# Will this change to a Trainium2 kernel pass its check?

The kernel runs 4 model parts in a row (aimv2, gmlpb, mamba370, rnnt) on the 8 cores of one Trainium2 chip. It is written with Tile and Bass and kept as a source tree under src/, which a build step joins into one file. The check builds it, runs it in the instruction-level simulator with the race detector on, and compares the outputs with a reference. The source before the change passes.

## The change

~~~diff
--- a/src/aimv2/attention.py
+++ b/src/aimv2/attention.py
@@ -10,7 +10,7 @@
 from src.common.pe import warm
 from src.common.section import behind, finished, section
 from src.gmlpb import offset
-from src.gmlpb.position import Turn, pad, permute
+from src.gmlpb.position import Turn, permute
 WEIGHTS = {1: "k", 2: "q", 3: "v"}
 FRONT = ("SQ0", "SQ1", "RT0", "SC0", "RT1", "T0", "SC1", "T1", "D0", "SQ2", "Wk", "D1", "RT2", "SC2", "k0a", "SQ3", "T2", "Wq", "RT3", "Ek0a",
          "D2", "q0a", "SC3", "SQ5", "T3", "Eq0a", "SQ4", "D3", "RT4", "SQ6", "SC4", "k0b", "SC5", "Ek0b", "T4", "SQ7", "q0b", "SQ8", "D4", "T5",
@@ -71,8 +71,6 @@
         k.pool.hold(nc.tensor)
         consts.rest(k)
         k.pool.hold(nc.gpsimd)
-        padded = pad(k, nc.gpsimd, k.pool, "recv2")
-        k.pool.hold(nc.gpsimd)
         permute(k, range(4, 8))
         permuted = k.pool.n
         s.need(nc.gpsimd, "SC9")
@@ -111,7 +109,6 @@
         finished(k, "wposT", *turned[2:])
         finished(k, "send1a", s.at["PD1"])
         finished(k, "send1b", s.at["PD2"])
-        finished(k, "recv2", (k.pool, padded))
         finished(k, ["rows", "cols", "urows", "ucols"], (vector_lane, rows), (k.dve, columns))
         finished(k, ["brows", "blhs", "spread", "h0"], (vector_lane, rows), (k.act, spread), (k.pe, counts[3]))
         finished(k, ["xo_0", "xo_1"], (own_lane, own))
--- a/src/aimv2/dense.py
+++ b/src/aimv2/dense.py
@@ -3,11 +3,12 @@
 from src.aimv2.project import Own
 from src.common import vectors
 from src.common.dims import ACT, GELU, LN_EXP, SILU
-from src.common.section import finished, section
+from src.common.section import behind as ending, finished, section
 from src.gmlpb import dense_in
 from src.gmlpb.loads import constants
-from src.gmlpb.position import Turn, pad
+from src.gmlpb.position import Turn
 from src.mamba370 import weights
+EARLY = 3
 ISSUE = {1: "down01", 2: "win1", 4: "win2", 5: "down10"}
 def dense(k):
     nc = k.nc
@@ -34,8 +35,6 @@
         for _ in range(2):
             copied = turn.copy(nc.scalar, k.act)
         def behind(g):
-            if g == 0:
-                pad(k, nc.vector, k.dve, "wposT")
             if g in ISSUE:
                 k.stream.issue(ISSUE[g])
             if g == 1:
@@ -47,6 +46,7 @@
         k.act(nc.scalar.activation(k["hf"][:], k["spread"][:, vectors.A_LOG], ACT.Exp))
         copied[0].hold(nc.tensor, copied[1])
         k.dve.hold(nc.tensor, ready[-2])
+        weights.tap_diagonals(k)
         pieces = [(k.bank[6], slice(0, 384)), (k.bank[4], slice(384, 512))]
         counts = [first_sums(k, 0, bank, cols=cols, late=(gate_up.GROUPS[-1][0], ready[-1])) for bank, cols in pieces]
         k.io[0].hold(nc.tensor, rows)
@@ -66,14 +66,19 @@
         counts = dense_in.first_half(k, banks)
         k.act.hold(nc.tensor, done[1])
         turn.tiles(seconds[0:2], 2)
-        sums = gate_up.later(k, 0, (k.bank[6], k.bank[4]))
+        pairs = (k.bank[6], k.bank[4]), seconds[0:2]
+        sums = gate_up.later(k, 0, pairs[0])
+        k.pe.hold(nc.sync, sums[1])
+        k.stream.issue("wout1")
         gelued = list(dense_in.gelu_first(k, counts, banks))
         for _ in range(2):
             turned = turn.copy(nc.vector, k.dve)
-        end = gate_up.later_out(k, 0, (k.bank[6], k.bank[4]), sums)
+        turned[0].hold(nc.tensor, turned[1])
+        gate_up.later(k, 1, pairs[1], 0, EARLY)
+        end = gate_up.later_out(k, 0, pairs[0], sums)
         finished(k, "wposT", turned)
         for b, c in zip((0, 3, 1, 2), [done[2], *gelued]):
             finished(k, f"bank{b}", (k.act, c))
-        finished(k, ["bank4", "bank6"], (k.dve, end))
-        finished(k, ["bank5", "bank7"], turned)
+        finished(k, ["bank4", "bank6", "hid"], (k.dve, end))
+        ending(k)
 
--- a/src/aimv2/gate_up.py
+++ b/src/aimv2/gate_up.py
@@ -31,8 +31,10 @@
     return counts
 def ahead(k, g, pair):
     _sums(k, pair, AHEAD[g], LAST, OWN, False)
-def later(k, g, pair):
-    return _sums(k, pair, LATER[g], LAST, D)
+def later(k, g, pair, lo=0, hi=None):
+    f0, cnt = LATER[g]
+    hi = cnt if hi is None else hi
+    return _sums(k, [p[:, D * lo:] for p in pair], (f0 + lo, hi - lo), LAST, D)
 def _tokens(g, bank):
     return bank[:, 0:D * LATER[g][1]].rearrange("p (i t) -> p i t", t=D)
 def later_tanh(k, g, bank, count):
--- a/src/gmlpb/config.py
+++ b/src/gmlpb/config.py
@@ -1,6 +1,7 @@
 T, DIM, HALF, OURS = 768, 512, 1536, 192
 TILES = 12
 U_GROUPS = [(0, 5), (5, 5), (10, 2)]
+RUN, RUNS = 16, 6
 def features(t):
     return [(OURS * t, 128)] if t < 8 else [(2 * OURS * (t - 8) + 128 + OURS * i, 64) for i in range(2)]
 def parts(q):
--- a/src/gmlpb/dense_out.py
+++ b/src/gmlpb/dense_out.py
@@ -3,16 +3,17 @@
 from src.common.dims import ABC, ALU, LN_EXP
 from src.common.pe import Feed, warm
 from src.common.section import behind, finished, section
+from src.gmlpb.spatial import FIRST
 from src.mamba370.own import norm_in, turned
 from src.rnnt import drive, loop
 def dense_out(k):
     nc, pe, dve = k.nc, k.pe, k.dve
     with section(k, "gmlpb_out"):
         nc.scalar.preload_act_table_set(LN_EXP)
-        prod, y = k["prod"], k["y1"]
+        prod, y, out = k["prod"], k["y1"], k.bank[4]
         u, row = k["uT"], slice(96, 97)
         k.stream.ready(nc.tensor, "wout0", "wout1")
-        nc.tensor.matmul(k.bank[5][0:ABC, :], k["ones"][row, 0:ABC], k["brow"][row, 0:512], start=True, stop=False)
+        nc.tensor.matmul(out[0:ABC, :], k["ones"][row, 0:ABC], k["brow"][row, 0:512], start=True, stop=False)
         for g in range(3):
             tiles = slice(4 * g, 4 * g + 4)
             if g < 2:
@@ -25,34 +26,34 @@
                 dve.hold(nc.sync)
                 k.stream.issue("down11")
             for t in range(4 * g, 4 * g + 4):
-                mm = nc.tensor.matmul(k.bank[5][0:ABC, :], prod[:, t, :], k[f"wout{t // 6}"][:, t % 6, :], start=False, stop=t == 11)
+                mm = nc.tensor.matmul(out[0:ABC, :], prod[:, t, :], k[f"wout{t // 6}"][:, t % 6, :], start=False, stop=t == 11)
         c = pe(mm)
-        multiplied = gate_up.later_mul(k, 1, (k.bank[0], k.bank[3]))
-        finished(k, "hid", (dve, multiplied))
         for h in range(2):
             k.stream.release(f"wout{h}", pe, c)
         pe.hold(nc.vector, c)
-        added = dve(nc.vector.tensor_tensor(y[:], k.bank[5][0:ABC, :], k["y0_0"][:, 0:512], ALU.add))
+        added = dve(nc.vector.tensor_tensor(y[:], out[0:ABC, :], k["y0_0"][:, 0:512], ALU.add))
         finished(k, "y1", (dve, added))
         k.first.take(5)
-        dve.hold(nc.tensor, multiplied)
-        rest = Feed(rest_sums(k, k.bank[0], 0, 4))
-        rest.take()
-        sent = norm_in(k, added, k.bank[6])
+        sent = norm_in(k, added, k.bank[0])
         finished(k, "send4", (dve, sent))
         copied = turned(k, added, k.bank[1])
         finished(k, "y1T", (k.act, copied))
+        multiplied = gate_up.later_mul(k, 1, (k.bank[5], k.bank[7]))
+        finished(k, "hid", (dve, multiplied))
         k.first.drain()
         summed = pe.n
-        first_part(k, k.bank[7], summed)
+        dve.hold(nc.vector, multiplied)
+        first_part(k, k.bank[FIRST], summed)
         loop.first(k, k.bank[3])
         drive.bias_columns(k)
+        dve.hold(nc.tensor, multiplied)
+        rest = Feed(rest_sums(k, k.bank[2], 0, 2))
         rest.drain()
         summed = pe.n
-        last = warm(k, k.bank[4], 2)
+        last = warm(k, k.bank[4], 1)
         k.pool(nc.gpsimd.memset(k["pre"][:, :, 0:4], 0.0))
-        rest_out(k, k.bank[0], summed, "x1_1")
-        finished(k, ["bank0", "bank1", "bank3", "bank5", "bank6", "bank7"], (pe, summed), (dve, dve.n), (k.act, copied))
+        rest_out(k, k.bank[2], summed, "x1_1")
+        finished(k, [f"bank{b}" for b in (0, 1, 2, 3, 5, FIRST, 7)], (pe, summed), (dve, dve.n), (k.act, copied))
         finished(k, "bank4", (pe, last))
         behind(k)
 
--- a/src/gmlpb/plan.py
+++ b/src/gmlpb/plan.py
@@ -1,13 +1,13 @@
 from src.common.arena import CONST, EXTRA, RECV
 from src.common.arena import WORK as W
 from src.common.dims import ABC, BF16, CORES, F32
-from src.gmlpb.config import DIM, HALF, T, TILES
+from src.gmlpb.config import DIM, HALF, OURS, RUN, RUNS, T, TILES
 WPP = [W + 12352, W + 13888, W + 16640, W + 18176, *(EXTRA + 1536 * i for i in range(4))]
 PLAN = {
-    **{f"wpp{i}": (WPP[i], [ABC, CORES, ABC], BF16) for i in range(8)},
+    **{f"wpp{i}": (WPP[i], [ABC, RUNS, CORES * RUN], BF16) for i in range(8)},
     "y1": (W + 15552, [ABC, DIM], BF16),
-    "wposT": (W + 20480, [128, CORES, T], BF16),
-    "goff": (W + 41728, [128, 2, T], F32),
+    "wposT": (W + 20480, [128, RUNS, T], BF16),
+    "goff": (W + 29696, [128, 2, T], BF16),
     "wsum": (CONST + 4448, [ABC, CORES], F32),
     "wdiag": (W + 51200, [ABC + 1, CORES, ABC], BF16),
     "brow": (W + 47872, [128, HALF], BF16),
@@ -20,7 +20,7 @@
     "prod": (W + 55968, [128, TILES, ABC], BF16),
     "gvn": (W + 59040, [ABC, HALF], BF16),
     "uT": (W + 62112, [128, TILES, ABC], BF16),
-    "recv2": (RECV + 2560, [128, CORES, 192], BF16),
+    "recv2": (RECV + 2560, [128, RUNS, OURS], BF16),
     "recv3_0": (RECV + 5632, [128, CORES, ABC], BF16),
     "recv3_1": (RECV + 7168, [128, CORES, ABC], BF16),
 }
--- a/src/gmlpb/position.py
+++ b/src/gmlpb/position.py
@@ -1,15 +1,16 @@
-from src.common.dims import A, AB, ABC, BF16
-def pad(k, engine, lane, name):
-    return lane(engine.memset(k[name][ABC:128], 0.0))
+from src.common.dims import ABC, BF16
+from src.gmlpb.config import RUN, RUNS
 def permute(k, tiles):
-    g = k.nc.gpsimd
+    g, copy = k.nc.gpsimd, k.nc.gpsimd.tensor_copy
     for t in tiles:
         name = f"wp{t // 4}"
         k.stream.ready(g, name)
-        src, out = k[name][:, t % 4, :], k[f"wpp{t}"]
-        g.tensor_copy(out[:, :, 0:A].rearrange("p c (i j) -> p c i j", i=10), src[:, 0:480].rearrange("p (i c j) -> p c i j", i=10, c=8))
-        g.tensor_copy(out[:, :, A:AB], src[:, 480:512].rearrange("p (c r) -> p c r", c=8))
-        c = k.pool(g.tensor_copy(out[:, :, AB:ABC], src[:, 512:768].rearrange("p (c r) -> p c r", c=8)))
+        src, out = k[name][:, t % 4, :], k[f"wpp{t}"][:].rearrange("p q (c t) -> p q c t", t=RUN)
+        last = src[:, 512:768].rearrange("p (c r) -> p c r", c=8)
+        copy(out[:, :, :, 0:10], src[:, 0:480].rearrange("p (i c j) -> p j c i", i=10, c=8))
+        copy(out[:, 0:4, :, 10], src[:, 480:512].rearrange("p (c r) -> p r c", c=8))
+        copy(out[:, 4:6, :, 10], last[:, :, 0:2].rearrange("p c r -> p r c"))
+        c = k.pool(copy(out[:, :, :, 11:16], last[:, :, 2:32].rearrange("p c (t q) -> p q c t", q=RUNS)))
         if t % 4 == 3:
             k.stream.release(name, k.pool, c)
 class Turn:
@@ -18,14 +19,14 @@
     def tiles(self, banks, first):
         k = self.k
         for t, bank in enumerate(banks, first):
-            ps = bank[:].bitcast(BF16)[0:ABC, 0:768].rearrange("p (c t) -> p c t", c=8)
-            for c in range(8):
-                last = k.nc.tensor.transpose(ps[:, c], k[f"wpp{t}"][:, c, :], k["ident"][0:ABC, 0:ABC])
+            ps = bank[:].bitcast(BF16)[:, 0:RUNS * ABC].rearrange("p (q t) -> p q t", q=RUNS)
+            for q in range(RUNS):
+                last = k.nc.tensor.transpose(ps[:, q], k[f"wpp{t}"][:, q, :], k["ident"][0:ABC, 0:ABC])
             self.open.append((t, ps, k.pe(last)))
     def copy(self, engine, lane):
         k = self.k
         t, ps, count = self.open.pop(0)
         k.pe.hold(engine, count)
         copy = engine.copy if engine is k.nc.scalar else engine.tensor_copy
-        return lane, lane(copy(k["wposT"][0:ABC, :, ABC * t:ABC * t + ABC], ps))
+        return lane, lane(copy(k["wposT"][:, :, ABC * t:ABC * t + ABC], ps))
 
--- a/src/gmlpb/spatial.py
+++ b/src/gmlpb/spatial.py
@@ -1,41 +1,35 @@
 from src.aimv2 import gate_up
+from src.aimv2.dense import EARLY
 from src.aimv2.down import first_pieces
 from src.common.dims import ALU
 from src.common.pe import Feed
 from src.common.section import behind, finished, section
-from src.gmlpb.config import parts
-from src.mamba370.weights import tap_diagonals
+from src.gmlpb.config import RUNS, parts
 BANKS = (0, 3, 1, 2)
+FIRST = 6
 def spatial(k):
     nc, pe = k.nc, k.pe
     with section(k, "gmlpb_spatial"):
         recv, wposT = k["recv2"], k["wposT"]
-        copied, started = [], False
+        copied = []
         for q in range(2):
             for th in range(2):
                 ps = k.bank[BANKS[2 * q + th]]
-                for c in range(8):
+                for r in range(RUNS):
                     for rows, cols in parts(q):
-                        mm = nc.tensor.matmul(ps[rows, 0:384], recv[:, c, cols], wposT[:, c, 384 * th:384 * th + 384], start=c == 0, stop=c == 7)
-                    if not started:
-                        started = True
-                        pe.hold(nc.sync, pe(mm))
-                        k.stream.issue("wout1")
+                        mm = nc.tensor.matmul(ps[rows, 0:384], recv[:, r, cols], wposT[:, r, 384 * th:384 * th + 384], start=r == 0, stop=r == RUNS - 1)
                 pe.hold(nc.vector, pe(mm))
                 out, off = (t.rearrange("p (c t) -> p c t", c=4) for t in (ps[:, 0:384], k["goff"][:, q, 384 * th:384 * th + 384]))
                 copied.append((k.dve, k.dve(nc.vector.scalar_tensor_tensor(k[f"send3_{q}"][:, 4 * th:4 * th + 4, :], out, k["ucols"][:, 12 + q:13 + q], off, ALU.mult, ALU.add))))
         for q in range(2):
             finished(k, f"send3_{q}", copied[2 * q + 1])
-        for i in range(2, 4):
-            finished(k, f"bank{BANKS[i]}", copied[i])
+        for b, c in zip(BANKS, copied):
+            finished(k, f"bank{b}", c)
+        pair = (k.bank[5], k.bank[7])
+        sums = gate_up.later(k, 1, pair, EARLY)
+        gate_up.later_tanh(k, 1, pair[0], sums[0])
+        k.first = Feed(first_pieces(k, 1, k.bank[FIRST], 0, 16))
+        k.first.take(3)
+        finished(k, f"bank{FIRST}", (pe, sums[1]))
         behind(k)
-        k.dve.hold(nc.vector)
-        tap_diagonals(k)
-        k.dve.hold(nc.tensor, copied[1][1])
-        pair = (k.bank[0], k.bank[3])
-        sums = gate_up.later(k, 1, pair)
-        gate_up.later_tanh(k, 1, pair[0], sums[0])
-        k.first = Feed(first_pieces(k, 1, k.bank[7], 0, 16))
-        k.first.take(3)
-        finished(k, "bank7", (pe, sums[1]))
 
--- a/src/rnnt/last.py
+++ b/src/rnnt/last.py
@@ -5,11 +5,11 @@
 from src.mamba370 import own
 from src.rnnt import drive, loop, mlp
 LOADS = {0: "rup0", 2: "rup1", 3: "rdn0", 5: "rdn1"}
-REST = (1, 1, 1, 1, 1, 0, 0, 1, 1, 1)
+REST = (1, 1, 1, 1, 1, 0, 1, 1, 1, 1)
 def last(k):
     nc = k.nc
     with section(k, "last"):
-        rest = Feed(rest_sums(k, k.bank[0], 4, 22))
+        rest = Feed(rest_sums(k, k.bank[0], 2, 22))
         padded = k.pool(nc.gpsimd.memset(k["trC"][:], 0.0))
         gained = own.gained(k)
         read = first_out(k, 1, k.bank[0], count=0)
--- a/src/schedule.py
+++ b/src/schedule.py
@@ -2,8 +2,8 @@
 from src.aimv2.attention import attention
 from src.aimv2.dense import dense
 from src.common import exchange, outputs
-from src.common.dims import ABC
 from src.gmlpb import loads as gmlpb_loads
+from src.gmlpb.config import RUN
 from src.gmlpb.dense_out import dense_out
 from src.gmlpb.spatial import spatial
 from src.mamba370 import loads as mamba_loads
@@ -26,7 +26,7 @@
     turn = "R e S t -> S e R t"
     exchange.send(k, (k["recv1a"][:], k["send1a"][:], turn), (k["recv1b"][:], k["send1b"][:], turn))
     dense(k)
-    exchange.send(k, (k["recv2"][0:ABC], k["gvn"][:].rearrange("p (s f) -> p s f", s=8), "R t S f -> S t R f"))
+    exchange.send(k, (k["recv2"][:], k["gvn"][:].rearrange("p (s f) -> p s f", s=8), f"R (t q) S f -> S (R t) q f;t={RUN}"))
     spatial(k)
     exchange.send(k, *[(k[f"recv3_{q}"][:], k[f"send3_{q}"][:], "R f S t -> S f R t") for q in range(2)])
     dense_out(k)
~~~

## Review

The change moves goff to W + 29696 as BF16 and reshapes wposT and recv2. Which lines of src/ name goff, wposT, recv2 and wpp, and so who loads, writes and reads them?

~~~text
$ grep -rnE 'goff|wposT|recv2|wpp|"wout1"|tap_diagonals|"wdiag"' src
src/aimv2/dense.py:38:                pad(k, nc.vector, k.dve, "wposT")
src/aimv2/dense.py:74:        finished(k, "wposT", turned)
src/aimv2/attention.py:74:        padded = pad(k, nc.gpsimd, k.pool, "recv2")
src/aimv2/attention.py:109:        finished(k, "goff", *added[2:])
src/aimv2/attention.py:110:        finished(k, ["wsum", "wdiag", "prow"], (k.pe, counts[3]))
src/aimv2/attention.py:111:        finished(k, "wposT", *turned[2:])
src/aimv2/attention.py:114:        finished(k, "recv2", (k.pool, padded))
src/schedule.py:29:    exchange.send(k, (k["recv2"][0:ABC], k["gvn"][:].rearrange("p (s f) -> p s f", s=8), "R t S f -> S t R f"))
src/gmlpb/plan.py:7:    **{f"wpp{i}": (WPP[i], [ABC, CORES, ABC], BF16) for i in range(8)},
src/gmlpb/plan.py:9:    "wposT": (W + 20480, [128, CORES, T], BF16),
src/gmlpb/plan.py:10:    "goff": (W + 41728, [128, 2, T], F32),
src/gmlpb/plan.py:12:    "wdiag": (W + 51200, [ABC + 1, CORES, ABC], BF16),
src/gmlpb/plan.py:23:    "recv2": (RECV + 2560, [128, CORES, 192], BF16),
src/gmlpb/dense_out.py:14:        k.stream.ready(nc.tensor, "wout0", "wout1")
src/gmlpb/offset.py:10:    g, d, copy = k.nc.gpsimd, k["wdiag"], k.nc.gpsimd.tensor_copy
src/gmlpb/offset.py:23:        last = k.nc.tensor.matmul(bank[rows, 0:384], k["spread"][0:ABC + 1, B_S][:, cols], k["wdiag"][:, 4 * th:4 * th + 4, :], start=True, stop=True)
src/gmlpb/offset.py:29:    return lane, lane(copy(k["goff"][:, q, 384 * th:384 * th + 384], bank[:, 0:384]))
src/gmlpb/position.py:9:        src, out = k[name][:, t % 4, :], k[f"wpp{t}"]
src/gmlpb/position.py:23:                last = k.nc.tensor.transpose(ps[:, c], k[f"wpp{t}"][:, c, :], k["ident"][0:ABC, 0:ABC])
src/gmlpb/position.py:30:        return lane, lane(copy(k["wposT"][0:ABC, :, ABC * t:ABC * t + ABC], ps))
src/gmlpb/spatial.py:7:from src.mamba370.weights import tap_diagonals
src/gmlpb/spatial.py:12:        recv, wposT = k["recv2"], k["wposT"]
src/gmlpb/spatial.py:19:                        mm = nc.tensor.matmul(ps[rows, 0:384], recv[:, c, cols], wposT[:, c, 384 * th:384 * th + 384], start=c == 0, stop=c == 7)
src/gmlpb/spatial.py:23:                        k.stream.issue("wout1")
src/gmlpb/spatial.py:25:                out, off = (t.rearrange("p (c t) -> p c t", c=4) for t in (ps[:, 0:384], k["goff"][:, q, 384 * th:384 * th + 384]))
src/gmlpb/spatial.py:33:        tap_diagonals(k)
src/mamba370/weights.py:20:def tap_diagonals(k):
~~~

The grep shows goff written at src/gmlpb/offset.py line 29 and read at src/gmlpb/spatial.py line 25; tap_diagonals is at src/mamba370/weights.py line 20. goff now takes W + 29696 to 32768 (2 x 768 x 2 bytes). Who else in the mamba370 plan lies at WORK offsets?

~~~text
$ grep -rnE '\(?(W|WORK|EXTRA|RECV) \+ |^(WORK|EXTRA|CONST|RECV)|\(RECV,|\(EXTRA,|\(W,' src/mamba370/plan.py
6:    "dtap": (W + 41856, [128, 16, 128], BF16),
7:    "dskip": (W + 45952, [128, 2, 128], BF16),
8:    "hn": (W + 16896, [AB, 512], BF16),
9:    "mjunk": (W + 17920, [AB, 512], BF16),
10:    "send4": (W + 18944, [128, 4, AB], BF16),
11:    "mstats": (W + 64896, [128, 8], F32),
12:    "recv4": (RECV + 8704, [128, CORES, 4, AB], BF16),
13:    "mhT": (W + 20448, [128, 4, T], BF16),
14:    "pre": (W + 24544, [128, 4, 516], BF16),
15:    "u": (W + 28672, [128, 4, T], BF16),
16:    "zs": (W + 9728, [128, 2, T], BF16),
20:    "run3": (W + 47872, [12, T], BF16),
21:    "runc": (W + 51968, [128, 4, 4], F32),
22:    "dtc": (W + 52032, [128, 4, 4], F32),
23:    "vd": (W + 52096, [128, 4, 4, 64], BF16),
24:    "gt": (W + 54144, [128, 1280], BF16),
25:    "fd0": (W + 56704, [128, 1280], BF16),
26:    "fd1": (W + 16896, [128, 1280], BF16),
27:    "lt0": (W + 59264, [128, 1280], BF16),
28:    "lt1": (W + 61824, [128, 1280], BF16),
29:    "dg0": (W + 6144, [128, 4, 128], F32),
30:    "dg1": (W + 49920, [128, 4, 128], F32),
31:    "th0": (W, [128, T], BF16),
32:    "th1": (W + 1024, [128, T], BF16),
33:    "th2": (W + 2048, [128, T], BF16),
34:    "th3": (W + 3072, [128, T], BF16),
35:    "send5_0": (EXTRA + 6144, [128, CORES, AB], BF16),
36:    "send5_1": (EXTRA + 7168, [128, CORES, AB], BF16),
37:    "recv5_0": (RECV + 12800, [128, CORES, AB], BF16),
38:    "recv5_1": (RECV + 13824, [128, CORES, AB], BF16),
39:    "sendb_0": (W, [128, CORES, 2, AB], BF16),
40:    "sendb_1": (W + 2048, [128, CORES, 2, AB], BF16),
41:    "recvb_0": (RECV, [128, CORES, 2, AB], BF16),
42:    "recvb_1": (RECV + 2048, [128, CORES, 2, AB], BF16),
43:    "gfull": (W + 20480, [128, 2, CORES, AB], BF16),
44:    "mg": (W + 24576, [128, 2, CORES, AB], BF16),
45:    "sq": (W + 26624, [128, 2, CORES, AB], BF16),
46:    "y2": (W + 22528, [AB, DIM], BF16),
47:    "y1T": (W + 19712, [128, 4, AB], BF16),
48:    "mrs": (W + 6144, [128, AB], F32),
(43 lines in all)
~~~

What does src/mamba370/weights.py write in tap_diagonals, halves and fold, and on which engines?

~~~text
$ cat -n src/mamba370/weights.py | sed -n '1,60p'
1	from src.common.dims import ALU
2	from src.common.vectors import SKIP, column
3	def halves(k):
4	    taps = column(k, "taps", 16)
5	    k.dve.hold(k.nc.vector)
6	    k.dve(k.nc.vector.tensor_scalar(taps, taps, 0.5, None, ALU.mult))
7	    k.dve(k.nc.vector.tensor_scalar(k["ghalf"][:], column(k, "mamba370_g_a", 8)[:, 4:8], 0.5, None, ALU.mult))
8	def fold(k, part):
9	    nc, dve, wf, cols = k.nc, k.dve, k["wf"], column(k, "mamba370_g_a", 8)
10	    name, src, n = ("wpg", k["wpg"], 260) if part == 2 else ("wzv", k["wzv"][:, part], 256)
11	    k.stream.ready(nc.vector, name)
12	    lo, g, half = 256 * part, k["ghalf"][:] if part == 0 else cols[:, 4:8], (0.5, ALU.mult) if part == 0 else (None,)
13	    for kt in range(4):
14	        last = nc.vector.tensor_scalar(wf[:, kt, lo:lo + n], src[:, kt, 0:n], cols[:, kt:kt + 1], half[0], ALU.mult, *half[1:])
15	    dve(last)
16	    dve.hold(nc.vector)
17	    for kt in range(4):
18	        last = nc.vector.scalar_tensor_tensor(wf[:, kt, lo:lo + n], src[:, kt + 4, 0:n], g[:, kt:kt + 1], wf[:, kt, lo:lo + n], ALU.mult, ALU.add)
19	    k.stream.release(name, dve, dve(last), last=part > 0)
20	def tap_diagonals(k):
21	    nc = k.nc
22	    for j in range(16):
23	        last = nc.vector.tensor_scalar(k["dtap"][:, j, :], k["ident"][:], column(k, "taps", 16)[:, j:j + 1], None, ALU.mult)
24	    for f in range(2):
25	        last = nc.vector.tensor_scalar(k["dskip"][:, f, :], k["ident"][:], k["spread"][:, SKIP][:, f:f + 1], None, ALU.mult)
26	    k.dve(last)
~~~

dtap lies at W + 41856 to 45952 and dskip up to 46464, inside the old goff (41728 to 47872), free of the new goff. What does src/aimv2/gate_up.py read and write in later, with which weights and release?

~~~text
$ cat -n src/aimv2/gate_up.py | sed -n '1,80p'
1	from src.common.dims import ABC, ACT, ALU, D, OWN
2	from src.common.lanes import Ring
3	AHEAD = [(0, 3), (3, 3)]
4	WHOLE = [(6, 2), (8, 2), (10, 2)]
5	PART = [(12, 5), (17, 5)]
6	GROUPS = AHEAD + WHOLE + PART
7	LATER = PART
8	FIRST, LAST, ALL = (0, ABC), (ABC, D), (0, OWN)
9	def _weight(k, which, f):
10	    if f < 20:
11	        name = f"{('gate', 'up')[which]}{f // 4}"
12	        return name, k[name][:, :, 128 * (f % 4):128 * (f % 4) + 128]
13	    return "gu5", k["gu5"][:, which, :, 128 * (f - 20):128 * (f - 20) + 128]
14	def _sums(k, pair, tiles, tokens, width, free=True):
15	    (f0, cnt), (t0, n) = tiles, tokens
16	    for f in range(f0, f0 + cnt):
17	        counts = []
18	        for which in range(2):
19	            name, w = _weight(k, which, f)
20	            k.stream.ready(k.nc.tensor, name)
21	            at = width * (f - f0) + (t0 if width == OWN else 0)
22	            for kt in range(8):
23	                last = k.nc.tensor.matmul(pair[which][:, at:at + n], w[:, kt, :], k["h2T"][:, kt, t0:t0 + n], start=kt == 0, stop=kt == 7)
24	            if f == f0 + cnt - 1 or f % 4 == 3:
25	                counts.append(k.pe(last))
26	        if free and (f % 4 == 3 or f == 21):
27	            for m in ("gate", "up") if f < 20 else ():
28	                k.stream.release(f"{m}{f // 4}", k.pe, k.pe.n)
29	            if f == 21:
30	                k.stream.release("gu5", k.pe, k.pe.n)
31	    return counts
32	def ahead(k, g, pair):
33	    _sums(k, pair, AHEAD[g], LAST, OWN, False)
34	def later(k, g, pair):
35	    return _sums(k, pair, LATER[g], LAST, D)
36	def _tokens(g, bank):
37	    return bank[:, 0:D * LATER[g][1]].rearrange("p (i t) -> p i t", t=D)
38	def later_tanh(k, g, bank, count):
39	    k.pe.hold(k.nc.scalar, count)
40	    k.dve.hold(k.nc.scalar)
41	    return k.act(k.nc.scalar.activation(k["dth"][:, 0:LATER[g][1]], _tokens(g, bank), ACT.Tanh, scale=0.5))
42	def later_mul(k, g, pair, count=0):
43	    nc, (f0, cnt) = k.nc, LATER[g]
44	    part = k["dpart"][:, 0:cnt]
45	    k.dve(nc.vector.scalar_tensor_tensor(part, k["dth"][:, 0:cnt], 1.0, _tokens(g, pair[0]), ALU.add, ALU.mult))
46	    k.pe.hold(nc.vector, count)
47	    k.dve.hold(nc.vector)
48	    return k.dve(nc.vector.scalar_tensor_tensor(k["hid"][:, f0:f0 + cnt, ABC:OWN], part, 0.5, _tokens(g, pair[1]), ALU.mult, ALU.mult))
49	def later_out(k, g, pair, counts):
50	    k.act.hold(k.nc.vector, later_tanh(k, g, pair[0], counts[0]))
51	    return later_mul(k, g, pair, counts[1])
52	def gate_up(k, ready, behind):
53	    nc, act, dve, hid = k.nc, k.act, k.dve, k["hid"]
54	    banks = Ring([(k.bank[2 * i], k.bank[2 * i + 1]) for i in range(2)])
55	    for lane, c in ready:
56	        lane.hold(nc.tensor, c)
57	    sg_read = {}
58	    for g, (f0, cnt) in enumerate(GROUPS):
59	        pair = banks.take(nc.tensor)
60	        tokens, width = (FIRST, OWN) if g < 2 else (ALL, OWN) if g < 5 else (FIRST, ABC)
61	        read = _sums(k, pair, (f0, cnt), tokens, width, g < 5)
62	        sg = k[f"sg{g % 2}"][:].rearrange("p i t -> p (i t)")[:, 0:width * cnt].rearrange("p (i t) -> p i t", t=width)
63	        view = [p[:, 0:width * cnt].rearrange("p (i t) -> p i t", t=width) for p in pair]
64	        k.pe.hold(nc.scalar, read[0])
65	        if g >= 2:
66	            dve.hold(nc.scalar, sg_read[g - 2])
67	        c = act(nc.scalar.activation(sg, view[0], ACT.Silu))
68	        act.hold(nc.vector, c)
69	        k.pe.hold(nc.vector, read[1])
70	        sg_read[g] = dve(nc.vector.tensor_tensor(hid[:, f0:f0 + cnt, 0:width], sg, view[1], ALU.mult))
71	        banks.give((act, c), (dve, sg_read[g]))
72	        behind(g)
73	    return [sg_read[g] for g in range(len(GROUPS))]
~~~

Where is the weight stream's class with issue, ready, release, restart and take?

~~~text
$ grep -rnE 'def (issue|ready|release|restart|take|hold|need|drain|__getitem__|warm)\(' src
src/aimv2/down.py:38:def release(k, *pieces):
src/aimv2/norm.py:39:    def drain(self, i):
src/aimv2/scores.py:7:    def take(self, name, reader):
src/common/kit.py:7:    def __getitem__(self, b):
src/common/kit.py:31:    def __getitem__(self, name):
src/common/stream.py:13:    def restart(self):
src/common/stream.py:15:    def take(self, engine):
src/common/stream.py:25:    def issue(self, upto):
src/common/stream.py:34:    def ready(self, engine, *names):
src/common/stream.py:38:    def release(self, name, lane, count, last=True):
src/common/lanes.py:4:    def restart(self):
src/common/lanes.py:12:    def hold(self, engine, count=None):
src/common/lanes.py:21:    def take(self, *engines):
src/common/lanes.py:33:    def need(self, engine, *names):
src/common/lanes.py:39:    def take(self, engine, buffer, reader):
src/common/pe.py:23:    def take(self, n=1):
src/common/pe.py:34:    def drain(self):
src/common/pe.py:37:def warm(k, bank, n, columns=512):
~~~

Which WORK bytes do the other gmlpb tiles take next to goff and dtap?

~~~text
$ cat -n src/gmlpb/plan.py | sed -n '1,40p'
1	from src.common.arena import CONST, EXTRA, RECV
2	from src.common.arena import WORK as W
3	from src.common.dims import ABC, BF16, CORES, F32
4	from src.gmlpb.config import DIM, HALF, T, TILES
5	WPP = [W + 12352, W + 13888, W + 16640, W + 18176, *(EXTRA + 1536 * i for i in range(4))]
6	PLAN = {
7	    **{f"wpp{i}": (WPP[i], [ABC, CORES, ABC], BF16) for i in range(8)},
8	    "y1": (W + 15552, [ABC, DIM], BF16),
9	    "wposT": (W + 20480, [128, CORES, T], BF16),
10	    "goff": (W + 41728, [128, 2, T], F32),
11	    "wsum": (CONST + 4448, [ABC, CORES], F32),
12	    "wdiag": (W + 51200, [ABC + 1, CORES, ABC], BF16),
13	    "brow": (W + 47872, [128, HALF], BF16),
14	    "gxn": (W + 50976, [ABC, DIM], BF16),
15	    "ghT": (W + 52000, [128, 4, ABC], BF16),
16	    "gstats": (W + 52768, [ABC, 32], F32),
17	    "gv": (W + 52896, [ABC, HALF], BF16),
18	    "send3_0": (W + 52896, [128, CORES, ABC], BF16),
19	    "send3_1": (W + 54432, [128, CORES, ABC], BF16),
20	    "prod": (W + 55968, [128, TILES, ABC], BF16),
21	    "gvn": (W + 59040, [ABC, HALF], BF16),
22	    "uT": (W + 62112, [128, TILES, ABC], BF16),
23	    "recv2": (RECV + 2560, [128, CORES, 192], BF16),
24	    "recv3_0": (RECV + 5632, [128, CORES, ABC], BF16),
25	    "recv3_1": (RECV + 7168, [128, CORES, ABC], BF16),
26	}
~~~

Which tiles of the aimv2 plan lie in the dtap bytes or the new goff bytes?

~~~text
$ cat -n src/aimv2/plan.py | sed -n '1,70p'
1	from src.aimv2.config import DIM, T, TILES
2	from src.common.arena import CONST, EXTRA, RECV
3	from src.common.arena import WORK as W
4	from src.common.dims import ABC, BF16, D, F32, OWN
5	XN, PT = 4, 8
6	PLAN = {
7	    "hT": (W, [128, 8, T], BF16),
8	    "wqkv": (W + 20480, [128, 3, 8, 128], BF16),
9	    "qT": (W + 26624, [128, T], BF16),
10	    "kT": (W + 29184, [128, T], BF16),
11	    "v": (W + 31744, [128, 10, 132], BF16),
12	    "garows": (W + 34400, [128, 8], BF16),
13	    "ga": (W + 34400 + 256, [128, 8], F32),
14	    "stats1": (W + 34688, [128, 2, 16], F32),
15	    "junk": (W + 34816, [128, DIM], BF16),
16	    "squares": (W + 31744, [128, DIM], BF16),
17	    **{f"xn{i}": (W + 36864 + 2048 * i, [128, DIM], BF16) for i in range(XN)},
18	    **{f"xt{i}": (W + 45056 + 2048 * i, [128, DIM], BF16) for i in range(TILES)},
19	    **{f"pT{i}": (W + 38912 + 1024 * i, [128, 512], BF16) for i in range(PT)},
20	    "diag": (W + 47104, [128, 4, 128], BF16),
21	    "nmb0": (W + 48128, [128, 512], BF16),
22	    "nmb1": (W + 49152, [128, 512], BF16),
23	    "mixn": (W + 50176, [128, 4, 128], BF16),
24	    "send1a": (RECV + 14848, [128, 8, ABC], BF16),
25	    "send1b": (EXTRA + 6144, [128, 8, D], BF16),
26	    "mx": (CONST + 5216, [128, 10, 4], F32),
27	    "nm": (CONST + 5376, [128, 10], F32),
28	    "rinv": (CONST + 5440, [128, 12], F32),
29	    "recv1a": (RECV, [128, 8, ABC], BF16),
30	    "recv1b": (RECV + 1536, [128, 8, D], BF16),
31	    "x1_0": (W, [ABC, DIM], F32),
32	    "x1_1": (W + 4096, [128, 512], F32),
33	    "h2_0": (W + 6144, [ABC, DIM], BF16),
34	    "h2_1": (W + 8192, [128, 512], BF16),
35	    "h2T": (W + 9216, [128, 8, OWN], BF16),
36	    "y0_0": (W + 12352, [ABC, DIM], BF16),
37	    "y0_1": (W + 14400, [128, 512], BF16),
38	    "stats2": (W + 15424, [128, 16], F32),
39	    "hid": (W + 32768, [128, 22, OWN], BF16),
40	    "sg0": (W + 39808, [128, 3, OWN], BF16),
41	    "sg1": (W + 40768, [128, 3, OWN], BF16),
42	    "x1p": (W + 39808, [ABC, 512], F32),
43	    "dth": (W + 15488, [128, 5, D], BF16),
44	    "dpart": (W + 39808, [128, 5, D], F32),
45	    "xo_0": (W + 59136, [ABC, DIM], BF16),
46	    "xo_1": (W + 61184, [128, 512], BF16),
47	}
~~~

The stream and kit files are src/common/stream.py and src/common/kit.py. gate_up.py lines 41 to 45 write dth on Scalar and read it on Vector. dth starts at W + 15488 and y1 at W + 15552. Which widths do A, AB, ABC, D and OWN have?

~~~text
$ grep -rnE '^.*\b(A|AB|ABC|D|OWN|CORES)\b.*=' src/common/dims.py
4:CORES = 8
7:A, B, C, D = 60, 4, 32, 64
8:AB, ABC, OWN = A + B, A + B + C, A + B + C + D
10:    return t[0:480, 0:width].rearrange("(i c j) f -> c i j f", i=STEPS, c=CORES, j=SEQ)
~~~

D is 64, so dth takes 15488 to 16128 (5 x 64 x 2) and y1 15552 to 16576 (512 x 2): they share 576 bytes. How does src/common/kit.py hand out tiles that share bytes?

~~~text
$ cat -n src/common/kit.py | sed -n '1,60p'
1	from src.common.arena import Arena
2	from src.common.dims import BF16
3	from src.common.lanes import Lane
4	class Banks:
5	    def __init__(self, k):
6	        self.k = k
7	    def __getitem__(self, b):
8	        if isinstance(b, slice):
9	            return [self[i] for i in range(8)[b]]
10	        if self.k.used is not None:
11	            self.k.used[f"bank{b}"] = self.k.arena.bank[b]
12	        return self.k.arena.bank[b]
13	class Kit:
14	    def __init__(self, tc, ins, outs, plans):
15	        self.tc, self.nc = tc, tc.nc
16	        self.ins, self.outs = {n: t[:] for n, t in ins.items()}, [o[:] for o in outs]
17	        self.arena = Arena(tc.nc)
18	        self.bank = Banks(self)
19	        self.plan = {n: p for plan in plans for n, p in plan.items()}
20	        self.kept, self.used = {}, None
21	        self.core = tc.nc.sync.partition_id()
22	        self.pe, self.act, self.dve, self.pool = self.engine_lanes = [Lane(tc, n) for n in ("pe", "act", "dve", "pool")]
23	        self.io = [Lane(tc, f"io{i}") for i in range(16)]
24	        self.lanes = [*self.engine_lanes, *self.io]
25	        self.loose = set(self.io)
26	    def place(self, name, offset, shape, dtype=BF16):
27	        t = self.kept[name] = self.arena.place(name, offset, shape, dtype)
28	        if self.used is not None:
29	            self.used[name] = t
30	        return t
31	    def __getitem__(self, name):
32	        if name not in self.kept:
33	            return self.place(name, *self.plan[name])
34	        if self.used is not None:
35	            self.used[name] = self.kept[name]
36	        return self.kept[name]
~~~

kit.py places both at fixed offsets with no owner check. In which order does the source of src/gmlpb/dense_out.py run later_mul against the write of y1?

~~~text
$ cat -n src/gmlpb/dense_out.py | sed -n '1,62p'
1	from src.aimv2 import gate_up
2	from src.aimv2.down import first_part, rest_out, rest_sums
3	from src.common.dims import ABC, ALU, LN_EXP
4	from src.common.pe import Feed, warm
5	from src.common.section import behind, finished, section
6	from src.mamba370.own import norm_in, turned
7	from src.rnnt import drive, loop
8	def dense_out(k):
9	    nc, pe, dve = k.nc, k.pe, k.dve
10	    with section(k, "gmlpb_out"):
11	        nc.scalar.preload_act_table_set(LN_EXP)
12	        prod, y = k["prod"], k["y1"]
13	        u, row = k["uT"], slice(96, 97)
14	        k.stream.ready(nc.tensor, "wout0", "wout1")
15	        nc.tensor.matmul(k.bank[5][0:ABC, :], k["ones"][row, 0:ABC], k["brow"][row, 0:512], start=True, stop=False)
16	        for g in range(3):
17	            tiles = slice(4 * g, 4 * g + 4)
18	            if g < 2:
19	                dve.hold(nc.tensor, dve(nc.vector.tensor_tensor(prod[:, tiles], k["recv3_0"][:, tiles], u[:, tiles], ALU.mult)))
20	            else:
21	                for i in range(2):
22	                    half = slice(64 * i, 64 * i + 64)
23	                    dve.hold(nc.tensor, dve(nc.vector.tensor_tensor(prod[half, tiles], k["recv3_1"][half].rearrange("p (j i) t -> p i j t", i=2)[:, i], u[half, tiles], ALU.mult)))
24	            if g == 0:
25	                dve.hold(nc.sync)
26	                k.stream.issue("down11")
27	            for t in range(4 * g, 4 * g + 4):
28	                mm = nc.tensor.matmul(k.bank[5][0:ABC, :], prod[:, t, :], k[f"wout{t // 6}"][:, t % 6, :], start=False, stop=t == 11)
29	        c = pe(mm)
30	        multiplied = gate_up.later_mul(k, 1, (k.bank[0], k.bank[3]))
31	        finished(k, "hid", (dve, multiplied))
32	        for h in range(2):
33	            k.stream.release(f"wout{h}", pe, c)
34	        pe.hold(nc.vector, c)
35	        added = dve(nc.vector.tensor_tensor(y[:], k.bank[5][0:ABC, :], k["y0_0"][:, 0:512], ALU.add))
36	        finished(k, "y1", (dve, added))
37	        k.first.take(5)
38	        dve.hold(nc.tensor, multiplied)
39	        rest = Feed(rest_sums(k, k.bank[0], 0, 4))
40	        rest.take()
41	        sent = norm_in(k, added, k.bank[6])
42	        finished(k, "send4", (dve, sent))
43	        copied = turned(k, added, k.bank[1])
44	        finished(k, "y1T", (k.act, copied))
45	        k.first.drain()
46	        summed = pe.n
47	        first_part(k, k.bank[7], summed)
48	        loop.first(k, k.bank[3])
49	        drive.bias_columns(k)
50	        rest.drain()
51	        summed = pe.n
52	        last = warm(k, k.bank[4], 2)
53	        k.pool(nc.gpsimd.memset(k["pre"][:, :, 0:4], 0.0))
54	        rest_out(k, k.bank[0], summed, "x1_1")
55	        finished(k, ["bank0", "bank1", "bank3", "bank5", "bank6", "bank7"], (pe, summed), (dve, dve.n), (k.act, copied))
56	        finished(k, "bank4", (pe, last))
57	        behind(k)
~~~

later_mul now comes after y1's write. Which lines of src/ name dth or y1, so that each writer and reader of the two tiles is known?

~~~text
$ grep -rnE '"dth"|"y1"|later_tanh|later_mul|later_out' src
src/aimv2/plan.py:43:    "dth": (W + 15488, [128, 5, D], BF16),
src/aimv2/dense.py:73:        end = gate_up.later_out(k, 0, (k.bank[6], k.bank[4]), sums)
src/aimv2/gate_up.py:38:def later_tanh(k, g, bank, count):
src/aimv2/gate_up.py:41:    return k.act(k.nc.scalar.activation(k["dth"][:, 0:LATER[g][1]], _tokens(g, bank), ACT.Tanh, scale=0.5))
src/aimv2/gate_up.py:42:def later_mul(k, g, pair, count=0):
src/aimv2/gate_up.py:45:    k.dve(nc.vector.scalar_tensor_tensor(part, k["dth"][:, 0:cnt], 1.0, _tokens(g, pair[0]), ALU.add, ALU.mult))
src/aimv2/gate_up.py:49:def later_out(k, g, pair, counts):
src/aimv2/gate_up.py:50:    k.act.hold(k.nc.vector, later_tanh(k, g, pair[0], counts[0]))
src/aimv2/gate_up.py:51:    return later_mul(k, g, pair, counts[1])
src/common/outputs.py:27:        return gather(k, ("y1_all", 768, 512, _tokens(k["y1"], ABC)))
src/gmlpb/plan.py:8:    "y1": (W + 15552, [ABC, DIM], BF16),
src/gmlpb/dense_out.py:12:        prod, y = k["prod"], k["y1"]
src/gmlpb/dense_out.py:30:        multiplied = gate_up.later_mul(k, 1, (k.bank[0], k.bank[3]))
src/gmlpb/dense_out.py:36:        finished(k, "y1", (dve, added))
src/gmlpb/spatial.py:37:        gate_up.later_tanh(k, 1, pair[0], sums[0])
src/mamba370/own.py:8:    nc, dve, act, y, st = k.nc, k.dve, k.act, k["y1"], k["mstats"]
src/mamba370/own.py:18:    view, c = flip(k, bank, k["y1"][0:AB, :], AB, 4)
~~~

Does src/mamba370/own.py hold the Vector engine on y1's write before the moved later_mul?

~~~text
$ cat -n src/mamba370/own.py | sed -n '1,50p'
1	from src.common.dims import AB, ACT, ALU, BF16, CORES
2	from src.common.pe import flip, flip_out, mm
3	from src.common.norms import rstd
4	from src.common.section import finished
5	from src.common.vectors import column
6	from src.mamba370.config import INNER
7	def norm_in(k, ready, bank):
8	    nc, dve, act, y, st = k.nc, k.dve, k.act, k["y1"], k["mstats"]
9	    dve.hold(nc.vector, ready)
10	    c = dve(nc.vector.scalar_tensor_tensor(k["mjunk"][:], y[0:AB, :], 1 / 512, y[0:AB, :], ALU.mult, ALU.mult, accum_out=st[0:AB, 0:1]))
11	    act.hold(nc.vector, rstd(k, st[0:AB, 1:2], st[0:AB, 0:1], [(dve, c)]))
12	    c = dve(nc.vector.tensor_scalar(k["hn"][:], y[0:AB, :], st[0:AB, 1:2], None, ALU.mult))
13	    dve.hold(nc.tensor, c)
14	    view, c = flip(k, bank, k["hn"][:], AB, 4)
15	    return flip_out(k, k["send4"][:], view, c)
16	def turned(k, ready, bank):
17	    k.dve.hold(k.nc.tensor, ready)
18	    view, c = flip(k, bank, k["y1"][0:AB, :], AB, 4)
19	    k.pe.hold(k.nc.scalar, c)
20	    return k.act(k.nc.scalar.copy(k["y1T"][:], view))
21	def gained(k):
22	    nc, out = k.nc, []
23	    for f in range(2):
24	        m = k[f"recv5_{f}"]
25	        c = k.dve(nc.vector.tensor_tensor(k["mg"][:, f], m[:], k["gfull"][:, f], ALU.mult))
26	        out.append((c, k.act(nc.scalar.activation(k["sq"][:, f], m[:], ACT.Square))))
27	    return out
28	def squares(k, ready, f, bank):
29	    k.act.hold(k.nc.tensor, ready[f][1])
30	    for c in range(CORES):
31	        last = mm(k, bank[:, 0:AB], k["ones"][:], k["sq"][:, f, c, :], f == c == 0, f == 1 and c == CORES - 1)
32	    return k.pe(last)
33	def scale(k, count, bank):
34	    return rstd(k, k["mrs"][:], bank[:, 0:AB], [(k.pe, count)], 1 / INNER)
35	def w_out(k, ready, bank):
36	    out = _tiles(bank)
37	    k.stream.ready(k.nc.tensor, "mwo0", "mwo1")
38	    for f in range(2):
39	        k.dve.hold(k.nc.tensor, ready[f][0])
40	        for c in range(CORES):
41	            for t in range(4):
42	                tile = 2 * c + f
43	                last = mm(k, out[:, t], k[f"mwo{tile // 8}"][:, tile % 8, 128 * t:128 * t + 128], k["mg"][:, f, c, :], f == c == t == 0, f == 1 and c == 7)
44	            if c % 4 == 3:
45	                if f == 1 and c == 7:
46	                    k.pe(last)
47	                    for h in range(2):
48	                        k.stream.release(f"mwo{h}", k.pe, k.pe.n)
49	                yield
50	def add_up(k, piece, bank):
~~~

own.py line 9 holds Vector on y1's write before norm_in, so later_mul's read of dth follows y1's write in order. The bytes are settled: later_mul reads dth after y1 is written over 576 of its bytes per partition. Still open are the bank 5 and 7 reuse and the BF16 goff's rounding. Does the check report the read of dth?

## Verdict

1. The change regroups the spatial contraction into 6 runs of 128 rows, makes goff BF16 at W + 29696, moves tap_diagonals and part of later(1) into dense, and moves later_mul(1) in dense_out.
2. Layout: token 6t + q gives (t, q) in wpp, in gvn's split and in recv2 alike; the full 128 rows need no padding.
3. goff ends at 29696 + 3072 = 32768, where hid begins. dtap (41856) and dskip (to 46464) lie inside the old goff's bytes, free of the new one.
4. Weightiest: dth takes W + 15488 to 16128 (5 x 64 x 2), y1 takes W + 15552 to 16576 (512 x 2). They share 576 bytes on partitions 0 to 95. spatial writes dth in later_tanh. Before, dense_out.py line 30 read dth before line 35 wrote y1. Now added writes y1, norm_in and turned follow, and then later_mul reads dth at gate_up.py line 45. own.py line 9 holds Vector on y1's write, so no race: the read surely finds y1's values, and hid's last five tiles spoil.
5. Open: the reuse of banks 5 and 7, the BF16 rounding of goff, and how the simulator reports a read through an alias. The read is of bytes now another tensor's.

Forecast: bad read.

## The check

~~~text
tile_stack_aimv2_gmlpb_mamba370_rnnt.py: 52 modules, 2279 lines
E   concourse.bass_interp.WorkerFailure: Worker process crashed during simulation: 1 (exit code 1), 2 (exit code 1), 3 (exit code 1), 4 (exit code 1), 5 (exit code 1), 6 (exit code 1), 7 (exit code 1), 8 (exit code 1)
E   Worker 1 raised RuntimeError: Attempt to read data for sbuf tensor timed_kernel/dth_2388 (id: 130) accessed memory that's potentially conflicting with
E     - timed_kernel/y1_2542 (debug: Some(OpDebugInfo(OpDebugInfoData { op_name: None, tensorizer_id: None, filename: Some("tile_stack_aimv2_gmlpb_mamba370_rnnt.py"), lineno: Some(42), bass_funcname: Some("common_arena__Arena.place"), kernel_name: Some("test_tile_stack_aimv2_gmlpb_mamba370_rnnt:timed_kernel"), 
E    [len(self.mem_ids) = 225]
E   caused by RuntimeError: in instruction I-2600: OpDebugInfo(OpDebugInfoData { op_name: None, tensorizer_id: None, filename: Some("tile_stack_aimv2_gmlpb_mamba370_rnnt.py"), lineno: Some(1143), bass_funcname: Some("aimv2_gate_up__later_mul"), kernel_name: Some("test_tile_stack_aimv2_gmlpb_mamba370_rnnt:timed_kernel"), 
E   (The other workers' errors are in this exception's `raised`, and on stderr.)
1 failed
~~~

## Finding the cause

The check reports later_mul's read of dth as conflicting with y1, so that hazard fired. dth needs other bytes, and the old goff's tail after dskip, W + 46464 to 47872, is a candidate. Which mamba370 tiles lie there?

~~~text
$ cat -n src/mamba370/plan.py | sed -n '1,50p'
1	from src.common.arena import CONST, EXTRA, RECV
2	from src.common.arena import WORK as W
3	from src.common.dims import AB, BF16, CORES, F32
4	from src.mamba370.config import DIM, T
5	PLAN = {
6	    "dtap": (W + 41856, [128, 16, 128], BF16),
7	    "dskip": (W + 45952, [128, 2, 128], BF16),
8	    "hn": (W + 16896, [AB, 512], BF16),
9	    "mjunk": (W + 17920, [AB, 512], BF16),
10	    "send4": (W + 18944, [128, 4, AB], BF16),
11	    "mstats": (W + 64896, [128, 8], F32),
12	    "recv4": (RECV + 8704, [128, CORES, 4, AB], BF16),
13	    "mhT": (W + 20448, [128, 4, T], BF16),
14	    "pre": (W + 24544, [128, 4, 516], BF16),
15	    "u": (W + 28672, [128, 4, T], BF16),
16	    "zs": (W + 9728, [128, 2, T], BF16),
17	    **{n: (CONST + 2688 + 64 * i, [128, 4, 4], F32) for i, n in enumerate(("xb", "ab", "da", "runp"))},
18	    "parts": (CONST + 3744, [128, 4, 12], BF16),
19	    "runt": (CONST + 3840, [128, 4, 4], F32),
20	    "run3": (W + 47872, [12, T], BF16),
21	    "runc": (W + 51968, [128, 4, 4], F32),
22	    "dtc": (W + 52032, [128, 4, 4], F32),
23	    "vd": (W + 52096, [128, 4, 4, 64], BF16),
24	    "gt": (W + 54144, [128, 1280], BF16),
25	    "fd0": (W + 56704, [128, 1280], BF16),
26	    "fd1": (W + 16896, [128, 1280], BF16),
27	    "lt0": (W + 59264, [128, 1280], BF16),
28	    "lt1": (W + 61824, [128, 1280], BF16),
29	    "dg0": (W + 6144, [128, 4, 128], F32),
30	    "dg1": (W + 49920, [128, 4, 128], F32),
31	    "th0": (W, [128, T], BF16),
32	    "th1": (W + 1024, [128, T], BF16),
33	    "th2": (W + 2048, [128, T], BF16),
34	    "th3": (W + 3072, [128, T], BF16),
35	    "send5_0": (EXTRA + 6144, [128, CORES, AB], BF16),
36	    "send5_1": (EXTRA + 7168, [128, CORES, AB], BF16),
37	    "recv5_0": (RECV + 12800, [128, CORES, AB], BF16),
38	    "recv5_1": (RECV + 13824, [128, CORES, AB], BF16),
39	    "sendb_0": (W, [128, CORES, 2, AB], BF16),
40	    "sendb_1": (W + 2048, [128, CORES, 2, AB], BF16),
41	    "recvb_0": (RECV, [128, CORES, 2, AB], BF16),
42	    "recvb_1": (RECV + 2048, [128, CORES, 2, AB], BF16),
43	    "gfull": (W + 20480, [128, 2, CORES, AB], BF16),
44	    "mg": (W + 24576, [128, 2, CORES, AB], BF16),
45	    "sq": (W + 26624, [128, 2, CORES, AB], BF16),
46	    "y2": (W + 22528, [AB, DIM], BF16),
47	    "y1T": (W + 19712, [128, 4, AB], BF16),
48	    "mrs": (W + 6144, [128, AB], F32),
49	    "mpart": (W + 6400, [128, 4, AB], F32),
50	    "y2T0": (W + 7424, [128, 4, AB], BF16),
~~~

Which rnnt tiles are placed near W + 46464 to 47104?

~~~text
$ grep -rnE 'W \+ |\(W,|k\.place\(|EXTRA \+|RECV \+' src/rnnt
src/rnnt/plan.py:6:    "rbias": (W + 46464, [128, 12], BF16),
src/rnnt/plan.py:7:    "h0T": (W + 46496, [128, 4, SEQ], BF16),
src/rnnt/plan.py:8:    **{n: (W + 46560 + 96 * i, [128, 4, SEQ], F32) for i, n in enumerate(("state0", "state1", "rg", "zg", "ng", "rn", "rn2", "gap", "part"))},
src/rnnt/plan.py:9:    "trC": (W + 53536, [128, 4, 64], BF16),
src/rnnt/plan.py:11:    "x3": (W + 54048, [128, 4, 64], F32),
src/rnnt/plan.py:12:    "rxb": (W + 55072, [128, 4, 64], BF16),
src/rnnt/plan.py:13:    "rhT": (W + 55584, [128, 4, 64], BF16),
src/rnnt/plan.py:14:    "rtmp": (W + 56096, [128, 4, 64], F32),
src/rnnt/plan.py:15:    "rhid": (W + 57120, [128, 16, 64], BF16),
src/rnnt/plan.py:16:    "y3": (W + 59168, [128, 256], BF16),
src/rnnt/plan.py:17:    "xlo": (W + 59680, [128, 4, 64], BF16),
src/rnnt/plan.py:18:    "xc": (W + 60192, [128, 4, 64], F32),
src/rnnt/plan.py:19:    "xg": (W + 61216, [128, 4, 64], F32),
src/rnnt/plan.py:20:    "xsq": (W + 62240, [128, 4, 64], BF16),
src/rnnt/plan.py:21:    "xrs": (W + 62752, [128, 64], F32),
~~~

Which other files under src/common place tiles in WORK?

~~~text
$ grep -rnE 'W \+ |WORK|k\.place\(|\.place\(' src/common
src/common/kit.py:27:        t = self.kept[name] = self.arena.place(name, offset, shape, dtype)
src/common/kit.py:33:            return self.place(name, *self.plan[name])
src/common/arena.py:7:WORK = 22 * KB
src/common/stream.py:24:        return self.k.place(name, RING + SLOT * s, shape)
~~~

Rnnt's rbias, h0T and nine state tiles take W + 46464 to 47424, which leaves 448 bytes of the tail, too few for dth's 640. W + 41088 to 41728, behind dpart (39808 + 1280), lies under sg1 and x1p. Where are x1p, dpart, sg0 and sg1 used?

~~~text
$ grep -rnE 'x1p|dpart|"sg|f"sg|def (first|rest)' src
src/aimv2/down.py:5:def first_pieces(k, n, bank, lo=0, hi=TILES, cols=slice(0, 512), late=(TILES, 0)):
src/aimv2/down.py:15:def first_sums(k, *args, **kwargs):
src/aimv2/down.py:18:def first_part(k, bank, count):
src/aimv2/down.py:20:    finished(k, ["x1_0", "x1p"], (k.dve, k.dve(k.nc.vector.tensor_tensor(k["x1p"][:], bank[0:ABC, :], k["x1_0"][:, 512:1024], ALU.add))))
src/aimv2/down.py:21:def first_out(k, n, bank, cols=slice(0, 512), count=None):
src/aimv2/down.py:24:    x = k["x1p"][:, cols] if n else k["x1_0"][:, place]
src/aimv2/down.py:28:def rest_sums(k, bank, lo, hi):
src/aimv2/down.py:42:def rest_out(k, bank, count, name):
src/aimv2/plan.py:40:    "sg0": (W + 39808, [128, 3, OWN], BF16),
src/aimv2/plan.py:41:    "sg1": (W + 40768, [128, 3, OWN], BF16),
src/aimv2/plan.py:42:    "x1p": (W + 39808, [ABC, 512], F32),
src/aimv2/plan.py:44:    "dpart": (W + 39808, [128, 5, D], F32),
src/aimv2/gate_up.py:46:    part = k["dpart"][:, 0:cnt]
src/aimv2/gate_up.py:64:        sg = k[f"sg{g % 2}"][:].rearrange("p i t -> p (i t)")[:, 0:width * cnt].rearrange("p (i t) -> p i t", t=width)
src/common/stream.py:13:    def restart(self):
src/common/lanes.py:4:    def restart(self):
src/common/consts.py:28:def first(k):
src/common/consts.py:32:def rest(k):
src/gmlpb/dense_in.py:48:def first_half(k, banks):
src/rnnt/loop.py:18:def first(k, bank):
~~~

What do first_out, first_part and rest_out in src/aimv2/down.py write and read, and on which engines?

~~~text
$ cat -n src/aimv2/down.py | sed -n '1,80p'
1	from src.common.dims import ABC, ALU, D
2	from src.common.pe import Feed
3	from src.common.section import finished
4	TILES = 22
5	def first_pieces(k, n, bank, lo=0, hi=TILES, cols=slice(0, 512), late=(TILES, 0)):
6	    nc = k.nc
7	    for f in range(lo, hi):
8	        if f == late[0]:
9	            k.dve.hold(nc.tensor, late[1])
10	        k.stream.ready(nc.tensor, f"down{n}{f // 8}")
11	        last = nc.tensor.matmul(bank[0:ABC, cols], k["hid"][:, f, 0:ABC], k[f"down{n}{f // 8}"][:, f % 8, cols], start=f == lo, stop=f == hi - 1)
12	        if f == hi - 1:
13	            k.pe(last)
14	        yield
15	def first_sums(k, *args, **kwargs):
16	    Feed(first_pieces(k, *args, **kwargs)).drain()
17	    return k.pe.n
18	def first_part(k, bank, count):
19	    k.pe.hold(k.nc.vector, count)
20	    finished(k, ["x1_0", "x1p"], (k.dve, k.dve(k.nc.vector.tensor_tensor(k["x1p"][:], bank[0:ABC, :], k["x1_0"][:, 512:1024], ALU.add))))
21	def first_out(k, n, bank, cols=slice(0, 512), count=None):
22	    k.pe.hold(k.nc.vector, count)
23	    place = slice(512 * n + cols.start, 512 * n + cols.stop)
24	    x = k["x1p"][:, cols] if n else k["x1_0"][:, place]
25	    c = k.dve(k.nc.vector.tensor_tensor(k["y0_0"][:, place], bank[0:ABC, cols], x, ALU.add))
26	    finished(k, "y0_0", (k.dve, c))
27	    return c
28	def rest_sums(k, bank, lo, hi):
29	    nc = k.nc
30	    for f in range(lo, hi):
31	        for n in range(2):
32	            k.stream.ready(nc.tensor, f"down{n}{f // 8}")
33	            last = nc.tensor.matmul(bank[D * n:D * n + D, :], k["hid"][:, f, ABC:ABC + D], k[f"down{n}{f // 8}"][:, f % 8, :], start=f == lo, stop=f == hi - 1)
34	        if f == hi - 1:
35	            k.pe(last)
36	        if f % 2:
37	            yield
38	def release(k, *pieces):
39	    for j in pieces:
40	        for n in range(2):
41	            k.stream.release(f"down{n}{j}", k.pe, k.pe.n)
42	def rest_out(k, bank, count, name):
43	    k.pe.hold(k.nc.vector, count)
44	    finished(k, name, (k.dve, k.dve(k.nc.vector.tensor_tensor(k[name][:], bank[:], k["x1_1"][:], ALU.add))))
~~~

What does src/gmlpb/dense_in.py drive on Vector?

~~~text
$ cat -n src/gmlpb/dense_in.py | sed -n '1,80p'
1	from src.common.dims import ABC, ACT, ALU
2	from src.common.pe import flip, flip_out
3	from src.common.norms import moments, rstd
4	from src.common.vectors import column
5	from src.gmlpb.config import DIM, HALF, U_GROUPS, features
6	def _weight(k, f, n):
7	    out = []
8	    while n:
9	        step = min(n, 1024 - f % 1024)
10	        out.append((f"win{f // 1024}", f % 1024, step))
11	        f, n = f + step, n - step
12	    return out
13	def norm_in(k, pieces, bank):
14	    nc, dve, act = k.nc, k.dve, k.act
15	    x, st, xn = k["y0_0"], k["gstats"], k["gxn"]
16	    c = moments(k, st[:, 0:2], st[:, 8:20], ((dve, add(), x[:, cols]) for add, cols in pieces))
17	    act.hold(nc.vector, rstd(k, st[:, 2:3], st[:, 1:2], [(dve, c)]))
18	    c = dve(nc.vector.tensor_scalar(xn[:], x[:, 0:DIM], st[:, 0:1], st[:, 2:3], ALU.subtract, ALU.mult))
19	    dve.hold(nc.tensor, c)
20	    view, c = flip(k, bank, xn[:], ABC, 4)
21	    return flip_out(k, k["ghT"][:], view, c, column(k, "gmlpb_g_a0", 8))
22	def open_second(k, banks):
23	    for j in range(3):
24	        k.nc.tensor.matmul(banks[j][0:ABC, :], k["ones"][32:33, 0:ABC], k["brow"][32:33, 512 * j:512 * j + 512], start=True, stop=False)
25	def second_half(k, ready, banks):
26	    nc, pe, act = k.nc, k.pe, k.act
27	    done = []
28	    for j in range(3):
29	        ps = banks[j]
30	        (name, c0, n), = _weight(k, HALF + 512 * j, 512)
31	        k.stream.ready(nc.tensor, name)
32	        for kt in range(4):
33	            k.dve.hold(nc.tensor, ready - 3 + kt)
34	            last = nc.tensor.matmul(ps[0:ABC, :], k["ghT"][:, kt, :], k[name][:, kt, c0:c0 + n], start=False, stop=kt == 3)
35	        pe.hold(nc.scalar, pe(last))
36	        done.append(act(nc.scalar.activation(k["gv"][:, 512 * j:512 * j + 512], ps[0:ABC, :], ACT.Gelu_apprx_tanh)))
37	    return done
38	def norm_second(k, done):
39	    st = k["gstats"]
40	    return moments(k, st[:, 0:2], st[:, 8:26], ((k.act, done[j], k["gv"][:, 512 * j:512 * j + 512]) for j in range(3)))
41	def rstd_second(k, ready):
42	    st = k["gstats"]
43	    return rstd(k, st[:, 2:3], st[:, 1:2], [(k.dve, ready)])
44	def scale_second(k, ready):
45	    st = k["gstats"]
46	    k.act.hold(k.nc.vector, ready)
47	    return k.dve(k.nc.vector.tensor_scalar(k["gvn"][:], k["gv"][:], st[:, 0:1], st[:, 2:3], ALU.subtract, ALU.mult))
48	def first_half(k, banks):
49	    nc, pe, out = k.nc, k.pe, []
50	    for g, (u0, cnt) in enumerate(U_GROUPS):
51	        for i in range(cnt):
52	            pieces = [w for f, n in features(u0 + i) for w in _weight(k, f, n)]
53	            k.stream.ready(nc.tensor, *[name for name, *_ in pieces])
54	            for kt in range(4):
55	                lo = 0
56	                for name, c0, n in pieces:
57	                    last = nc.tensor.matmul(banks[g][lo:lo + n, ABC * i:ABC * i + ABC], k[name][:, kt, c0:c0 + n], k["ghT"][:, kt, :], start=kt == 0, stop=kt == 3)
58	                    lo += n
59	        out.append(pe(last))
60	    for j in range(3):
61	        k.stream.release(f"win{j}", pe, pe.n)
62	    return out
63	def gelu_first(k, counts, banks):
64	    for g, (u0, cnt) in enumerate(U_GROUPS):
65	        k.pe.hold(k.nc.scalar, counts[g])
66	        for i in range(cnt):
67	            last = k.nc.scalar.activation(k["uT"][:, u0 + i, :], banks[g][:, ABC * i:ABC * i + ABC], ACT.Gelu_apprx_tanh, bias=k["ucols"][:, u0 + i:u0 + i + 1])
68	        yield k.act(last)
~~~

dpart ends at W + 41088 (39808 + 5 x 64 x 4), dtap starts at 41856, and x1p's one write in src/aimv2/down.py line 20 comes after the moved later_mul. Do dth's tanh values then survive until later_mul reads them, with the rest of the check passing?

The message names a read of dth in later_mul that meets bytes last written through y1. dth takes W + 15488 to 16128 and y1 takes W + 15552 to 16576. spatial's later_tanh writes dth. dense_out formerly ran later_mul before the tensor_tensor that writes y1. The change moved later_mul behind added, norm_in and turned, so y1 overwrote 576 bytes of dth per partition on 96 partitions first. At W + 41088 to 41728 dth lies after dpart and before dtap. sg1 is there too, but its reads are on Vector and later_tanh holds Scalar on them. x1p is there too, written in first_part, after the hold on multiplied.

~~~diff
--- a/src/aimv2/plan.py
+++ b/src/aimv2/plan.py
@@ -40,7 +40,7 @@
     "sg0": (W + 39808, [128, 3, OWN], BF16),
     "sg1": (W + 40768, [128, 3, OWN], BF16),
     "x1p": (W + 39808, [ABC, 512], F32),
-    "dth": (W + 15488, [128, 5, D], BF16),
+    "dth": (W + 41088, [128, 5, D], BF16),
     "dpart": (W + 39808, [128, 5, D], F32),
     "xo_0": (W + 59136, [ABC, DIM], BF16),
     "xo_1": (W + 61184, [128, 512], BF16),
~~~

The read of dth should find the bytes that later_tanh wrote, because nothing shown writes W + 41088 to 41728 between the two. The check likely passes; the parts that stay unproven are the reuse of banks 5 and 7 and the BF16 rounding of goff.

~~~text
tile_stack_aimv2_gmlpb_mamba370_rnnt.py: 52 modules, 2279 lines
Relative error of output 0 in the simulator: 3.594e-03
Relative error of output 1 in the simulator: 5.526e-03
Relative error of output 2 in the simulator: 7.375e-03
Relative error of output 3 in the simulator: 8.583e-03
1 passed
~~~

## Why

In src/gmlpb/dense_out.py the change moves later_mul behind the addition that writes y1. The plans place dth at W + 15488 to 16128 and y1 at W + 15552 to 16576, so they share 576 bytes per partition on 96 partitions. later_tanh fills dth in the spatial section; y1 then overwrites part of it, and later_mul reads it afterwards. The check stopped in later_mul, at a read of dth potentially conflicting with y1. Moving only dth, to W + 41088, let the changed kernel pass, which bears the mechanism out.

In these runs, dth and y1 on shared bytes held where later_mul's read of dth came before y1's write and failed where it came after; the later order held once dth lay apart from y1.

Read before the verdict: src/mamba370/weights.py:1-60, src/aimv2/gate_up.py:1-80, src/gmlpb/plan.py:1-40, src/aimv2/plan.py:1-70, src/common/kit.py:1-60, src/gmlpb/dense_out.py:1-62, src/mamba370/own.py:1-50.
